# Will this change to a Trainium2 kernel pass its check?

The kernel runs 3 model parts in a row (opt, t5dec, granited) on the 8 cores of one Trainium2 chip. It is written with Tile and Bass and kept as a source tree under src/, which a build step joins into one file. The check builds it, runs it in the instruction-level simulator with the race detector on, and compares the outputs with a reference. The source before the change passes.

## The change

~~~diff
--- a/src/common/kernel.py
+++ b/src/common/kernel.py
@@ -18,7 +18,7 @@
         return self.ranks[engine.engine]
 class Layer:
     def __init__(self, k, name, out, broadcasts=False):
-        self.k, self.tc, self.nc = k, k.tc, k.nc
+        self.k, self.tc, self.nc, self.name = k, k.tc, k.nc, name
         self.ins = {key.removeprefix(name + "_"): v for key, v in k.ins.items() if key.startswith(name + "_")}
         self.out = out
         self.mem = Memory(k.arena, name)
--- a/src/common/loads.py
+++ /dev/null
@@ -1,13 +0,0 @@
-from src.common.stream import Load
-from src.common.types import P
-def runs(w, tiles):
-    return w.rearrange("(p k) c -> p k c", k=tiles)
-def blocks(w):
-    return w.rearrange("(k p) c -> p k c", p=P)
-def fill(layer, name, src, view=None, desc=None):
-    t = layer.tile(name)
-    return [Load(t, view(t) if view else t[:], src, desc)]
-def fill_parts(layer, name, srcs):
-    t = layer.tile(name)
-    return [Load(t, t[:, n], src) for n, src in enumerate(srcs)]
-
--- a/src/common/stream.py
+++ b/src/common/stream.py
@@ -1,5 +1,6 @@
 from typing import Any, NamedTuple
 from src.common.order import behind
+from src.common.types import P
 RING = 16
 class Load(NamedTuple):
     tile: Any
@@ -13,7 +14,15 @@
         self.tc, self.nc = tc, tc.nc
         self.ring = [tc.alloc_semaphore(f"stream{n}") for n in range(RING)]
         self.issued, self.depth = 0, RING
-        self.units = []
+        self.units = {}
+    def give(self, layer, units):
+        self.units[layer.name] = dict(units)
+    def take(self, layer, *names, after=(), tap=None, done=None):
+        units = [self.units[layer.name].pop(name) for name in names]
+        loads = [load for unit in units for load in unit()]
+        return self.issue(loads, after, tap, done) if loads else None
+    def advance(self, layer, count, after=()):
+        return self.take(layer, *[*self.units[layer.name]][:count], after=after)
     def issue(self, loads, after=(), tap=None, done=None):
         tc, nc = self.tc, self.nc
         turns = [self.ring[(self.issued + n) % self.depth] for n in range(len(loads))]
@@ -36,12 +45,19 @@
         for inst in after:
             behind(tc, section, inst, "the stream leaves the DMA engines to others")
         return section
-    def give(self, units):
-        self.units += units
-    def advance(self, count, after=()):
-        units, self.units = self.units[:count], self.units[count:]
-        loads = [load for unit in units for load in unit()]
-        return self.issue(loads, after) if loads else None
     def small(self, queue, out, src):
         return queue.dma_start(out=out, in_=src)
+    def finish(self):
+        left = {layer: [*units] for layer, units in self.units.items() if units}
+        assert not left, f"never loaded: {left}"
+def fill(layer, name, src, view=None, desc=None):
+    t = layer[name]
+    return [Load(t, view(t) if view else t[:], src, desc)]
+def fill_parts(layer, name, srcs, part=lambda t, n: t[:, n]):
+    t = layer[name]
+    return [Load(t, part(t, n), src) for n, src in enumerate(srcs)]
+def runs(w, tiles):
+    return w.rearrange("(p k) c -> p k c", k=tiles)
+def blocks(w):
+    return w.rearrange("(k p) c -> p k c", p=P)
 
--- a/src/granited/plan.py
+++ b/src/granited/plan.py
@@ -1,6 +1,6 @@
 from src.common.arena import need
 from src.common.exchange import Block
-from src.common.loads import blocks, fill, fill_parts, runs
+from src.common.stream import blocks, fill, fill_parts, runs
 from src.common.types import BF16, CORES, D, F32, HEAD, KT, OWN, P
 from src.granited.config import BATCH, GRP, HID, KT_PITCH, LAYERS
 STAGES = tuple(f"{part}{l}" for l in range(LAYERS) for part in ("attn", "mlp"))
@@ -58,7 +58,7 @@
             units += first + [(self.vc, l), (self.wo, l)]
             units += [(self.wgu, l, n) for n in range(4)]
             units += [(self.kc, l + 1)] * (l + 1 < LAYERS) + [(self.wd, l, a) for a in range(2)]
-        return [lambda unit=unit, args=args: unit(*args) for unit, *args in units]
+        return {f"{unit.__name__}{args}": lambda unit=unit, args=args: unit(*args) for unit, *args in units}
     def wq(self, l):
         return fill(self.g, f"wq{l}", runs(self.ins["w_q"][l], KT))
     def wkv(self, l):
--- a/src/granited/setup.py
+++ b/src/granited/setup.py
@@ -5,10 +5,10 @@
 from src.granited.plan import Units
 def start(g):
     g.batches = iter((START, *(n for row in BATCHES for n in row)))
-    g.stream.give(Units(g).in_order())
+    g.stream.give(g, Units(g).in_order())
     g.sems = {name: g.tc.alloc_semaphore(name) for name in ("turned", "copied_dve", "copied_act")}
 def advance(g, *gate):
-    g.stream.advance(next(g.batches), gate)
+    g.stream.advance(g, next(g.batches), gate)
 def load_small(g):
     angles, nat, small, queue = g.tile("angles"), g["x_nat"], g.stream.small, g.nc.scalar
     small(queue, nat[BATCH : BATCH + LAYERS, :], g.ins["g_a"][:, :])
--- a/src/main.py
+++ b/src/main.py
@@ -17,7 +17,6 @@
     "t5dec": (t5dec_plan.STAGES, t5dec_plan.TILES, t5dec_plan.BANKS),
     "granited": (granited_plan.STAGES, granited_plan.TILES, granited_plan.BANKS),
 }
-EARLY_UNITS = 5
 def input_shard_spec():
     return {f"{layer}_{name}": cut for layer, spec in SPECS.items() for name, cut in spec().items()}
 def tile_stack_opt_t5dec_granited_kernel(tc, ins, outs):
@@ -25,17 +24,16 @@
     with k.arena, tc.manual_schedule():
         t, g = Layer(k, "t5dec", outs[1], broadcasts=True), Layer(k, "granited", outs[2])
         s = opt.setup(k, outs[0], next_rows=t["x"])
-        units, sizes = t5dec_plan.first_units(t)
-        k.stream.give(units)
-        opt.run(s, sizes[:EARLY_UNITS], later=lambda: self_attention.prepare(t))
+        k.stream.give(t, t5dec_plan.units(t))
+        opt.run(s, t, t5dec_plan.FIRST.values(), later=lambda: self_attention.prepare(t))
         rows = g["x_nat"][0:BATCH, :]
         with k.exchange.block(t, t5dec_plan.BLOCK, [g["x_nat"]]):
             k.stream.depth = RING
-            k.stream.advance(len(units) - EARLY_UNITS)
             t5dec.attend(t)
             arrived = t5dec.feed_forward(t)
             granited.prepare(g, arrived)
             t5dec.finish(t, rows)
         with k.exchange.block(g, granited_plan.BLOCK):
             granited.run(g, t["res"][0:BATCH, :])
+        k.stream.finish()
 
--- a/src/opt/prompt.py
+++ b/src/opt/prompt.py
@@ -2,19 +2,17 @@
 from src.common.evacuate import evacuate
 from src.common.matmul import turn
 from src.common.norms import root_exp, root_log
-from src.common.stream import Load
 from src.common.types import ALU, BF16, KT, OWN, P
 from src.opt.config import CHUNKS
-from src.opt.weights import bulk_load
+from src.opt.weights import QUARTERS, bulk_load
 def prompt(s):
     nc, add, x = s.nc, s.plan.add, s.ins["x"]
     h_ready, prev = [], []
     for c in range(CHUNKS):
-        rows, x_full = slice(c * P, (c + 1) * P), s.tile(f"x_full{c}")
+        rows, x_full = slice(c * P, (c + 1) * P), s[f"x_full{c}"]
         loads, pieces = [], 4 if c == 0 else 1
         for i in range(pieces):
-            emit = lambda rows=rows, x_full=x_full: s.stream.issue([Load(x_full, x_full[:], x[rows, :])])
-            emit = emit if c else None
+            emit = (lambda c=c: s.stream.take(s, f"x{c}")) if c else None
             loads += [bulk_load(s, f"x.0.{c}.{i}", 2.0 / pieces, (), emit)] * (4 // pieces)
         h_ready.append(first_norm(s, c, x_full, loads))
         x_own = s.tile(f"x_own{c}")
@@ -28,21 +26,19 @@
     return h_ready, prev
 def load_and_measure(s, x_full, stats, mv):
     nc, measured = s.nc, s.tc.alloc_semaphore("measured")
-    cols = [slice(i * 512, (i + 1) * 512) for i in range(4)]
     def measure(landed):
-        for i in range(4):
+        for i, cols in enumerate(QUARTERS):
             landed(nc.vector, i)
-            nc.vector.bn_stats(stats[:, i, :], x_full[:, cols[i]])
+            nc.vector.bn_stats(stats[:, i, :], x_full[:, cols])
         nc.vector.drain()
         nc.vector.bn_aggr(mv[:], stats[:]).then_inc(measured, 1)
-    loads = [Load(x_full, x_full[:, part], s.ins["x"][0:P, part]) for part in cols]
-    return s.stream.issue(loads, tap=measure, done={(measured, 1): [x_full, stats, mv]})
+    return s.stream.take(s, "x0", tap=measure, done={(measured, 1): [x_full, stats, mv]})
 def first_norm(s, c, x_full, loads):
     nc, add = s.nc, s.plan.add
     stats, mv, rstd, xn = (s.tile(f"{name}{c}") for name in ("bn", "mv", "rstd", "x_norm"))
     quarters = []
     for i, load in enumerate(loads):
-        emit = lambda i=i: nc.vector.bn_stats(stats[:, i, :], x_full[:, i * 512 : (i + 1) * 512])
+        emit = lambda i=i: nc.vector.bn_stats(stats[:, i, :], x_full[:, QUARTERS[i]])
         quarters.append(add(f"bn.0.{c}", "DVE", 0.6, [load], emit if c else None))
     emit = lambda: nc.vector.bn_aggr(mv[:], stats[:])
     agg = add(f"aggr.0.{c}", "DVE", 0.2, quarters, emit if c else None)
--- a/src/opt/setup.py
+++ b/src/opt/setup.py
@@ -2,7 +2,6 @@
 from src.common.consts import causal
 from src.common.evacuate import evacuate
 from src.common.matmul import keep_warm
-from src.common.stream import Load
 from src.common.types import BF16, KT, OWN, P
 from src.opt.config import CHUNKS, LAYERS, MASKED, T, WARM_UP
 from src.opt.plan import N_VROWS, OWN_NORMS, VROWS
@@ -55,9 +54,9 @@
             gb.append(load(own[:, 2 * n + which, :], src, "POOL"))
     s.c_own_gb = add("gb32", "DVE", 0.1, gb, lambda: nc.vector.tensor_copy(s.own_gb32[:], own[:]), rank=-60)
     s.c_bias = []
-    for i, (name, layer) in enumerate((("b_o", 0), ("b_down", 0), ("b_o", 1), ("b_down", 1))):
-        load = Load(s.bias[i], s.bias[i][:], ins[name][layer : layer + 1, :].to_broadcast([P, OWN]))
-        s.c_bias.append(bulk_load(s, f"bias.{layer}.0.{i}", 0.25, (), lambda load=load: s.stream.issue([load])))
+    for i in range(2 * LAYERS):
+        emit = lambda i=i: s.stream.take(s, f"bias{i}")
+        s.c_bias.append(bulk_load(s, f"bias.{i // 2}.0.{i}", 0.25, (), emit))
     s.c_vcol = []
     for group in range(2):
         def columns(group=group):
--- a/src/opt/stages.py
+++ b/src/opt/stages.py
@@ -58,13 +58,13 @@
     for stats in s.stats:
         s.nc.gpsimd.memset(stats[:], 0.0)
     return s
-def run(s, next_sizes, later):
+def run(s, behind, sizes, later):
     with s.exchange.block(s, BLOCK, [s.next_rows]) as x:
+        w = Weights(s)
         setup_consts(s)
         load_vectors(s)
-        w = Weights(s)
         add_layers(s, w, Traffic(s.plan, x))
-        w.prefetch(next_sizes, [*s.users["down", 0], *s.users["qkvo", 1]], WINDOWS["next", 1])
+        w.prefetch(behind, sizes, [*s.users["down", 0], *s.users["qkvo", 1]], WINDOWS["next", 1])
         s.plan.add("later", "POOL", 2.0, s.users["up", 1], later, rank=-90)
         s.plan.trace(s.tc)
 
--- a/src/opt/weights.py
+++ b/src/opt/weights.py
@@ -1,8 +1,9 @@
 from concourse import bass
-from src.common.loads import blocks, fill, runs
+from src.common.stream import blocks, fill, fill_parts, runs
 from src.common.types import D, KT, OWN, P
-from src.opt.config import HID, PAIRS
+from src.opt.config import CHUNKS, HID, LAYERS, PAIRS
 from src.opt.plan import MATRICES
+QUARTERS = [slice(i * D // 4, (i + 1) * D // 4) for i in range(4)]
 def bulk_load(s, name, time, after, emit, lane="lane"):
     issue = s.plan.add("W" + name, "SP", 0.47, after, emit, acquire=(lane,))
     return s.plan.add("M" + name, "DMA", time, [issue], lat=2.0, release=[(issue, lane)])
@@ -12,6 +13,19 @@
     def __init__(self, s):
         self.s, self.nc, self.ins = s, s.nc, s.ins
         self.loaded, self.bases = {}, None
+        s.stream.give(s, self._units())
+    def _units(self):
+        s, x = self.s, self.ins["x"]
+        units = {"x0": lambda: fill_parts(s, "x_full0", [x[0:P, q] for q in QUARTERS], lambda t, i: t[:, QUARTERS[i]])}
+        for c in range(1, CHUNKS):
+            units[f"x{c}"] = lambda c=c: fill(s, f"x_full{c}", x[c * P : (c + 1) * P, :])
+        for i, (layer, name) in enumerate((l, n) for l in range(LAYERS) for n in ("b_o", "b_down")):
+            row = self.ins[name][layer : layer + 1, :].to_broadcast([P, OWN])
+            units[f"bias{i}"] = lambda i=i, row=row: fill(s, f"bias{i}", row)
+        for (key, layer), m in MATRICES.items():
+            for k in range(0, m.tiles, m.per_load):
+                units[f"{key}{layer}_{k}"] = lambda key=key, layer=layer, k=k: self._matrix(key, layer, k)
+        return units
     def slot(self, key, layer, k):
         n = MATRICES[key, layer].per_load
         return self.s[f"{key}{layer}_{k - k % n}"][:, k % n, :]
@@ -20,37 +34,35 @@
             b = self.nc.sync.snap(self.s.k.rank(self.nc.sync) % 2)
             self.bases = {n: [self.nc.sync.snap(side * n) for side in (b, 1 - b)] for n in (HID, OWN, D // 2)}
         return self.bases[n][slot]
-    def _source(self, key, layer, k, nk):
-        src = self.ins["w_" + key][layer]
+    def _matrix(self, key, layer, k):
+        src, nk, view = self.ins["w_" + key][layer], MATRICES[key, layer].per_load, None
         if key in "qkv" and layer == 0:
-            return runs(src, KT)[:, k : k + nk, :]
-        if key in ("o", "down"):
+            src = runs(src, KT)[:, k : k + nk, :]
+        elif key in ("o", "down"):
             n = OWN if key == "o" else HID
             slot, m = divmod(k, n // P)
-            return blocks(src[bass.ds(self._base(n, slot) + m * P, nk * P), :])
-        side, q = divmod(k // 2, PAIRS)
-        rows = src[bass.ds(self._base(D // 2, side) + q * OWN, -(-nk // 2) * OWN), :]
-        if nk == 1:
-            return rows.rearrange("(p i) f -> p i f", i=2)[:, k % 2 : k % 2 + 1, :]
-        return rows.rearrange("(q p i) f -> p q i f", p=P, i=2)
-    def _issue(self, key, layer, k):
-        nk = MATRICES[key, layer].per_load
-        src = self._source(key, layer, k, nk)
-        view = None if len(src.shape) == 3 else lambda t: t[:].rearrange("p (q i) f -> p q i f", i=2)
-        return self.s.stream.issue(fill(self.s, f"{key}{layer}_{k}", src, view))
+            src = blocks(src[bass.ds(self._base(n, slot) + m * P, nk * P), :])
+        else:
+            side, q = divmod(k // 2, PAIRS)
+            src = src[bass.ds(self._base(D // 2, side) + q * OWN, -(-nk // 2) * OWN), :]
+            if nk == 1:
+                src = src.rearrange("(p i) f -> p i f", i=2)[:, k % 2 : k % 2 + 1, :]
+            else:
+                src, view = src.rearrange("(q p i) f -> p q i f", p=P, i=2), lambda t: t[:].rearrange("p (q i) f -> p q i f", i=2)
+        return fill(self.s, f"{key}{layer}_{k}", src, view)
     def load(self, key, layer, after=(), window=None):
         m = MATRICES[key, layer]
         time = P * m.per_load * m.cols * 2 / (290e3 if window else 240e3)
         self.loaded[key, layer] = []
         for k in range(0, m.tiles, m.per_load):
-            emit = lambda k=k: self._issue(key, layer, k)
+            emit = lambda k=k: self.s.stream.take(self.s, f"{key}{layer}_{k}")
             hold = [self._milestone(window[0] + (window[1] - window[0]) * k / m.tiles)] if window else []
             name, lane = f"{key}.{layer}.0.{k}", "slow" if window else "lane"
             self.loaded[key, layer].append(bulk_load(self.s, name, time, [*after, *hold], emit, lane))
-    def prefetch(self, sizes, after, window):
+    def prefetch(self, layer, sizes, after, window):
         for n, size in enumerate(sizes):
             hold = self._milestone(window[0] + (window[1] - window[0]) * n / len(sizes))
-            emit = lambda: self.s.stream.advance(1)
+            emit = lambda: self.s.stream.advance(layer, 1)
             bulk_load(self.s, f"next.1.0.{n}", P * size / 290e3, [*after, hold], emit, "slow")
     def _milestone(self, work):
         done = 0.0
--- a/src/t5dec/cross.py
+++ b/src/t5dec/cross.py
@@ -4,10 +4,9 @@
 from src.common.norms import root_by_power
 from src.common.softmax import exp_rows, min_of_scaled
 from src.common.types import ALU, BF16, CORES, F32, HEAD, KT, P, flat
-from src.t5dec.config import DOWN_AHEAD, DOWN_BEHIND, EPS, HALF, S, UNITS_X, WARM_MIX2, WARM_U2
+from src.t5dec.config import EPS, HALF, S, UNITS_X, WARM_MIX2, WARM_U2
 from src.t5dec.ffn import residual_by_token
 from src.t5dec.memory import memory_units
-from src.t5dec.plan import down_loads, third_loads
 from src.t5dec.project import project_residual, send_square_sums
 def half(a):
     return slice(HALF * a, HALF * a + HALF)
@@ -70,7 +69,7 @@
     evacuate(nc, "DVE", out[:], ps[:])
     st.exchange.to_all(f"mix2{a}", every, flat(out), SPREAD)
 def cross_attention(st):
-    st.stream.issue(third_loads(st, DOWN_AHEAD))
+    st.stream.take(st, "ffn, second half")
     query(st, 0, 2)
     scales(st, 4)
     query(st, 1, 3)
@@ -104,6 +103,6 @@
     x2, sq = project_residual(st, "co", "wco", slots, st["o_x"], st["x1g"], st["g_m"], (2, 4), send)
     send_square_sums(st, "co", sq, 5, st["rows2"])
     copied = residual_by_token(st, x2, (0, 1))
-    st.stream.issue(down_loads(st, DOWN_BEHIND), after=[copied])
+    st.stream.take(st, "down", after=[copied])
     st.warm(WARM_U2, 3)
 
--- a/src/t5dec/plan.py
+++ b/src/t5dec/plan.py
@@ -1,9 +1,9 @@
 from src.common.arena import need
 from src.common.consts import LATER
 from src.common.exchange import Block
-from src.common.loads import fill, runs
+from src.common.stream import fill, runs
 from src.common.types import BF16, CORES, D, F32, KT, P
-from src.t5dec.config import C, DESC_BUSY, DESC_FREE, FL, HALF, HL, KF, OWN_TILES, RT, S, T
+from src.t5dec.config import C, DESC_BUSY, DESC_FREE, DOWN_AHEAD, DOWN_BEHIND, FL, HALF, HL, KF, OWN_TILES, RT, S, T
 STAGES = ("self", "units", "cross", "ffn")
 BANKS = {}
 EARLY = "opt.up1"
@@ -80,17 +80,19 @@
 def _ffn(st, n, desc):
     part = lambda src: runs(st.ins[src], KT)[:, 4 * n : 4 * n + 4, :]
     return fill(st, f"wg{n}", part("w_gate"), desc=desc) + fill(st, f"wu{n}", part("w_up"), desc=desc)
-def down_loads(st, parts):
+def _down(st, parts):
     src = runs(st.ins["w_down"], KF)
     return [load for n in parts for load in fill(st, f"wd{n}", src[:, 5 * n : 5 * n + 5, :], desc=DESC_FREE)]
-def first_units(st):
+FIRST = {"wq": 8192, "wk": 8192, "wv": 8192, "mem0": 4096, "mem1": 4096}
+def units(st):
     row, square, mem = (lambda name, of=of: of(st, name) for of in (_row, _square, _mem))
-    units = [lambda: row("g_a") + square("wq"), lambda: square("wk"), lambda: square("wv"), lambda: mem(0)]
-    units += [lambda: mem(1), lambda: square("wck"), lambda: mem(2) + row("g_c") + row("g_m"), lambda: square("wcv")]
-    units += [lambda: mem(3), lambda: square("wo"), lambda: square("wcq")]
-    return units, [8192, 8192, 8192, 4096, 4096, 8192, 4096, 8192, 4096, 8192, 8192]
-def second_loads(st):
-    return _ffn(st, 0, DESC_BUSY) + _ffn(st, 1, DESC_BUSY) + _square(st, "wco")
-def third_loads(st, parts):
-    return _ffn(st, 2, DESC_FREE) + _ffn(st, 3, DESC_FREE) + down_loads(st, parts)
+    out = {"wq": lambda: row("g_a") + square("wq"), "wk": lambda: square("wk"), "wv": lambda: square("wv")}
+    out |= {"mem0": lambda: mem(0), "mem1": lambda: mem(1)}
+    out["rest"] = lambda: (
+        square("wck") + mem(2) + row("g_c") + row("g_m") + square("wcv") + mem(3) + square("wo") + square("wcq")
+    )
+    out["ffn, first half"] = lambda: _ffn(st, 0, DESC_BUSY) + _ffn(st, 1, DESC_BUSY) + square("wco")
+    out["ffn, second half"] = lambda: _ffn(st, 2, DESC_FREE) + _ffn(st, 3, DESC_FREE) + _down(st, DOWN_AHEAD)
+    out["down"] = lambda: _down(st, DOWN_BEHIND)
+    return out
 
--- a/src/t5dec/stages.py
+++ b/src/t5dec/stages.py
@@ -3,14 +3,14 @@
 from src.t5dec.ffn import down_project, hidden
 from src.t5dec.memory import memory_units, share_tiles, start_units
 from src.t5dec.output import output
-from src.t5dec.plan import second_loads
 from src.t5dec.project import out_project
 from src.t5dec.self_attention import own_columns, self_attention
 def attend(st):
     x = st.exchange
+    st.stream.take(st, "rest")
     own_columns(st)
     self_attention(st)
-    st.stream.issue(second_loads(st))
+    st.stream.take(st, "ffn, first half")
     start_units(st)
     memory_units(st, UNITS_B)
     share_tiles(st)
~~~

## Review

The diff replaces the list in Stream.units with a dictionary per layer and adds take, which calls issue even with tap and done arguments. This read of src/common/stream.py asks how issue assigns ring semaphores, what it tells the scheduler about tiles, and what depth does to the ring.

~~~text
$ cat -n src/common/stream.py | sed -n '1,50p'
1	from typing import Any, NamedTuple
2	from src.common.order import behind
3	RING = 16
4	class Load(NamedTuple):
5	    tile: Any
6	    out: Any
7	    src: Any
8	    desc: int | None = None
9	class Section(NamedTuple):
10	    ins: Any
11	class Stream:
12	    def __init__(self, tc):
13	        self.tc, self.nc = tc, tc.nc
14	        self.ring = [tc.alloc_semaphore(f"stream{n}") for n in range(RING)]
15	        self.issued, self.depth = 0, RING
16	        self.units = []
17	    def issue(self, loads, after=(), tap=None, done=None):
18	        tc, nc = self.tc, self.nc
19	        turns = [self.ring[(self.issued + n) % self.depth] for n in range(len(loads))]
20	        self.issued += len(loads)
21	        done, total = dict(done or {}), {}
22	        for sem, load in zip(turns, loads):
23	            total[sem.name] = total.get(sem.name, 0) + 16
24	            done[sem, total[sem.name]] = [load.tile]
25	        sent = {}
26	        with tc.tile_critical(done=done, name="stream"):
27	            section = Section(tc.active_crit_inst)
28	            for sem, load in zip(turns, loads):
29	                if sent.get(sem.name):
30	                    nc.sync.wait_ge(sem, sent[sem.name])
31	                how = {} if load.desc is None else {"max_dma_last_dim": load.desc}
32	                nc.sync.dma_start(out=load.out, in_=load.src, **how).then_inc(sem, 16)
33	                sent[sem.name] = sent.get(sem.name, 0) + 16
34	            if tap:
35	                tap(lambda engine, n: engine.wait_ge(turns[n], 16))
36	        for inst in after:
37	            behind(tc, section, inst, "the stream leaves the DMA engines to others")
38	        return section
39	    def give(self, units):
40	        self.units += units
41	    def advance(self, count, after=()):
42	        units, self.units = self.units[:count], self.units[count:]
43	        loads = [load for unit in units for load in unit()]
44	        return self.issue(loads, after) if loads else None
45	    def small(self, queue, out, src):
46	        return queue.dma_start(out=out, in_=src)
~~~

Each issue opens a tile_critical, assigns ring semaphores modulo depth, and counts 16 per load within that section only. The diff also turns layer.tile(name) in fill into layer[name], and s.tile into s[...] for x_full. This read of src/common/kernel.py asks how Layer.tile and Layer indexing differ.

~~~text
$ cat -n src/common/kernel.py | sed -n '1,60p'
1	from src.common.arena import Arena, Memory
2	from src.common.consts import TILES, Constants
3	from src.common.exchange import Exchange
4	from src.common.matmul import accumulate, keep_warm
5	from src.common.stream import Stream
6	from src.common.types import P
7	class Kernel:
8	    def __init__(self, tc, ins, outs, layers):
9	        self.tc, self.nc, self.ins, self.outs = tc, tc.nc, ins, outs
10	        self.arena = Arena(tc, layers | {"const": ((), TILES, {})})
11	        self.stream = Stream(tc)
12	        self.exchange = Exchange(tc)
13	        self.const = Constants(self)
14	        self.ranks = {}
15	    def rank(self, engine):
16	        if engine.engine not in self.ranks:
17	            self.ranks[engine.engine] = engine.snap(engine.partition_id())
18	        return self.ranks[engine.engine]
19	class Layer:
20	    def __init__(self, k, name, out, broadcasts=False):
21	        self.k, self.tc, self.nc = k, k.tc, k.nc
22	        self.ins = {key.removeprefix(name + "_"): v for key, v in k.ins.items() if key.startswith(name + "_")}
23	        self.out = out
24	        self.mem = Memory(k.arena, name)
25	        self.tile, self.bank = self.mem.tile, self.mem.bank
26	        self.stream, self.exchange, self.const = k.stream, k.exchange, k.const
27	        self.each = self.exchange.sent.free if broadcasts else None
28	    def __getitem__(self, name):
29	        if name not in self.mem.tiles:
30	            self.tile(name)
31	        return self.mem[name]
32	    def mm(self, out, lhsT, rhs, start, stop):
33	        return self.accumulate(out, [(lhsT, rhs)], start, stop)
34	    def accumulate(self, out, pairs, start=True, stop=True):
35	        return accumulate(self.nc, out, pairs, start, stop, self.each)
36	    def warm(self, n, bank):
37	        keep_warm(self.nc, self.bank(bank, [P, 4 * P], name="warm"), self.const["zeros"], n)
~~~

Layer indexing calls self.tile only if the name is absent from self.mem.tiles, then reads self.mem[name]; self.tile is Memory.tile, imported from src/common/arena.py. This read asks whether Memory.tile can be called twice for one name, and how tiles are placed.

~~~text
$ cat -n src/common/arena.py | sed -n '1,80p'
1	import math
2	from typing import NamedTuple
3	from concourse import mybir
4	from src.common.types import BF16, F32
5	KIB = 1024
6	CAPACITY = 207 * KIB
7	ALIGN = 32
8	BANK = 2 * KIB
9	BANKS = 8
10	class Need(NamedTuple):
11	    shape: tuple
12	    dtype: object
13	    first: str | None
14	    last: str | None
15	    at: float | None
16	    slots: int
17	def need(shape, dtype=BF16, first=None, last=None, at=None, slots=1):
18	    return Need(tuple(shape), dtype, first, last, at, slots)
19	def slot_bytes(shape, dtype):
20	    return -(-math.prod(shape[1:]) * mybir.dt.size(dtype) // ALIGN) * ALIGN
21	def place(needs, stages):
22	    at, taken = {}, []
23	    size = {name: n.slots * slot_bytes(n.shape, n.dtype) for name, (_, _, n) in needs.items()}
24	    for name in sorted(needs, key=lambda name: (needs[name][2].at is None, -size[name])):
25	        first, last, n = needs[name]
26	        lo, hi = stages.index(first), stages.index(last)
27	        assert lo <= hi, name
28	        busy = sorted((a, b, other) for a, b, f, l, other in taken if f <= hi and lo <= l)
29	        if n.at is None:
30	            spot = 0
31	            for a, b, _ in busy:
32	                if spot + size[name] <= a:
33	                    break
34	                spot = max(spot, b)
35	        else:
36	            spot = int(n.at * KIB)
37	            clash = [other for a, b, other in busy if a < spot + size[name] and spot < b]
38	            assert not clash, f"{name} is pinned onto {clash}"
39	        assert spot + size[name] <= CAPACITY, f"no bytes left for {name}"
40	        at[name] = spot
41	        taken.append((spot, spot + size[name], lo, hi, name))
42	    return at
43	class Arena:
44	    def __init__(self, tc, layers):
45	        stages = [f"{layer}.{stage}" for layer, (own, _, _) in layers.items() for stage in own]
46	        self.needs, self.sets = {}, {}
47	        for layer, (own, needs, sets) in layers.items():
48	            for name, n in needs.items():
49	                ends = (n.first or (own or stages)[0], n.last or (own or stages)[-1])
50	                first, last = (s if "." in s else f"{layer}.{s}" for s in ends)
51	                self.needs[f"{layer}.{name}"] = (first, last, n)
52	            self.sets |= {f"{layer}.{name}": banks for name, banks in sets.items()}
53	        self.at = place(self.needs, stages)
54	        self.sbuf = tc.tile_pool(name="arena", bufs=1)
55	        self.psum = tc.psum_pool(name="banks", bufs=1)
56	    def __enter__(self):
57	        self.sbuf_pool, self.psum_pool = self.sbuf.__enter__(), self.psum.__enter__()
58	        return self
59	    def __exit__(self, *args):
60	        self.psum.__exit__(*args)
61	        self.sbuf.__exit__(*args)
62	class Memory:
63	    def __init__(self, arena, layer):
64	        self.arena, self.layer, self.tiles = arena, layer, {}
65	    def tile(self, name, shape=None):
66	        key = f"{self.layer}.{name}"
67	        n = self.arena.needs[key][2]
68	        shape = list(shape or n.shape)
69	        assert slot_bytes(shape, n.dtype) <= slot_bytes(n.shape, n.dtype), name
70	        how = dict(tag=key, bufs=n.slots) if n.slots > 1 else {}
71	        self.tiles[name] = self.arena.sbuf_pool.tile(shape, n.dtype, name=name, offset=self.arena.at[key], **how)
72	        return self.tiles[name]
73	    def bank(self, where, shape, dtype=F32, name=None):
74	        if isinstance(where, int):
75	            return self.arena.psum_pool.tile(list(shape), dtype, name=name or f"bank{where}", offset=BANK * where)
76	        first, banks = self.arena.sets[f"{self.layer}.{where}"]
77	        how = dict(tag=f"{self.layer}.{where}", bufs=banks, offset=BANK * first)
78	        return self.arena.psum_pool.tile(list(shape), dtype, name=name or where, **how)
79	    def __getitem__(self, name):
80	        return self.tiles[name]
~~~

Memory.tile makes a new tile on every call and overwrites tiles[name], so a second fill of one name got a new tile before and now would reuse the old tile object. This read of src/granited/plan.py, whose unit list becomes a dictionary, asks which names its units fill and whether any is filled twice.

~~~text
$ cat -n src/granited/plan.py | sed -n '7,86p'
7	BANKS = {"s": (0, 1), "kt": (2, 2), "mm": (4, 3), "small": (7, 1)}
8	EARLY = "t5dec.ffn"
9	def _weights():
10	    out = {}
11	    for l in range(LAYERS):
12	        before = EARLY if l == 0 else f"mlp{l - 1}"
13	        for name, width in (("wq", OWN), ("wk", HEAD), ("wv", HEAD), ("wo", OWN), ("vc", 4 * HEAD)):
14	            out[f"{name}{l}"] = need([P, KT, width], BF16, before, f"attn{l}")
15	        out[f"kc{l}"] = need([P, 64 * HEAD], BF16, f"attn{l - 1}" if l else EARLY, f"mlp{l - 1}" if l else "attn0")
16	        out |= {f"wgu{l}{n}": need([P, 2, KT // 4, HID], BF16, before, f"mlp{l}") for n in range(4)}
17	        out |= {f"wd{l}{n}": need([P, KT, OWN], BF16, f"attn{l}", f"mlp{l}") for n in range(2)}
18	    return out
19	def _sets(slots, tiles, first=None):
20	    return {name: need(shape, *dtype, first=first, slots=slots) for name, (shape, *dtype) in tiles.items()}
21	_COLUMN = ([P, 1], F32)
22	TILES = {
23	    **_weights(),
24	    "x_nat": need([BATCH + 2 * LAYERS, D], BF16, "t5dec.self", "attn0"),
25	    "xt_in": need([P, KT, BATCH], BF16, "attn0", "attn0"),
26	    **_sets(1, first=EARLY, tiles={
27	        "angles": ([1, 2, 32],), "mask": ([P, BATCH],), "ones_over_d": ([P, P],), "keep": ([P, 2, HEAD],),
28	        "swap": ([P, 2, 2, 32],), "angles_wide": ([1, 2, 4, 32],), "cos_sin": ([P, 2], F32), "rot_full": ([P, P],),
29	        "rot_q0": ([P, P],), "rot_q1": ([P, P],), "rot_k": ([P, P],), "rep_m": ([P, 4, BATCH],),
30	        "gains": ([P, KT, 2 * LAYERS],), "gain_g_a": ([P, KT, BATCH],), "gain_g_m": ([P, KT, BATCH],),
31	        "qx": ([P, BATCH * 32 + 32],), "ptx": ([P, 4, 16 * 32 + 32],), "kt": ([P, BATCH, KT_PITCH],),
32	    }),
33	    **_sets(1, {
34	        "wkv": ([P, KT, 2 * HEAD],), "xg": ([P, KT, BATCH],), "qkv": ([P, 3, BATCH],), "vrep": ([P, BATCH, GRP],),
35	        "p": ([P, 2, P],), "vxp": ([P, HEAD], F32), "mixn": ([P, HEAD],), "hid": ([P, P],), "last": ([P, 2, BATCH],),
36	        **{name: ([P, P], F32) for name in ("hz", "th", "zu")},
37	    }),
38	    **_sets(2, {
39	        "diag": ([P, BATCH], F32), "dsum": _COLUMN, "hi32": ([P, BATCH],), "lo32": ([P, BATCH],), "hi1": ([P, 1],),
40	        "lo1": ([P, 1],), "root32": ([P, BATCH], F32), "rstd32": ([P, BATCH], F32), "xr": ([P, 2, BATCH], F32),
41	        **{name: _COLUMN for name in ("root1", "rstd1", "bias", "sums", "pn", "tot", "rinv", "pr", "hr")},
42	        "x_send": ([P, 2 * BATCH],), "mix_send": ([HEAD, 2, 2 * BATCH],), "h_send": ([P, P],), "fin": ([BATCH, P, 2],),
43	    }),
44	    **_sets(1, first=EARLY, tiles={
45	        **{f"mg{l}": ([P, CORES, 2 * BATCH],) for l in range(2)}, **{f"xm{l}": ([P, KT, BATCH],) for l in range(2)},
46	        **{f"hg{l}": ([P, 2, KT * BATCH],) for l in range(2)}, **{f"xa{l}": ([P, KT, BATCH],) for l in range(2)},
47	        "out_rows": ([BATCH, D],),
48	    }),
49	}
50	BLOCK = Block(4 * LAYERS, (*(f"{name}{l}" for name in ("mg", "xm", "hg", "xa") for l in range(2)), "out_rows"))
51	class Units:
52	    def __init__(self, g):
53	        self.g, self.ins = g, g.ins
54	    def in_order(self):
55	        units = []
56	        for l in range(LAYERS):
57	            first = [(self.wq, l), (self.wkv, l)] if l else [(self.kc, 0), (self.wkv, 0), (self.wq, 0)]
58	            units += first + [(self.vc, l), (self.wo, l)]
59	            units += [(self.wgu, l, n) for n in range(4)]
60	            units += [(self.kc, l + 1)] * (l + 1 < LAYERS) + [(self.wd, l, a) for a in range(2)]
61	        return [lambda unit=unit, args=args: unit(*args) for unit, *args in units]
62	    def wq(self, l):
63	        return fill(self.g, f"wq{l}", runs(self.ins["w_q"][l], KT))
64	    def wkv(self, l):
65	        return [load for name in ("k", "v") for load in fill(self.g, f"w{name}{l}", runs(self.ins["w_" + name][l], KT))]
66	    def kc(self, l):
67	        src = self.ins["k_past"][l].rearrange("b o (q s) e -> (b o q) s e", q=4)
68	        return fill(self.g, f"kc{l}", src, lambda t: t[:].rearrange("p (s e) -> p s e", e=HEAD))
69	    def vc(self, l):
70	        src = self.ins["v_past"][l].rearrange("(b1 b2) o (p c) e -> (b2 o p) b1 (c e)", b2=2, c=4)
71	        return fill(self.g, f"vc{l}", src)
72	    def wo(self, l):
73	        return fill(self.g, f"wo{l}", blocks(self.ins["w_o"][l]))
74	    def wgu(self, l, n):
75	        rows = slice(n * KT // 4, (n + 1) * KT // 4)
76	        srcs = [runs(self.ins[name][l], KT)[:, rows, :] for name in ("w_gate", "w_up")]
77	        return fill_parts(self.g, f"wgu{l}{n}", srcs)
78	    def wd(self, l, half):
79	        return fill(self.g, f"wd{l}{half}", self.ins["w_down"][l].rearrange("(a p c) n -> a p c n", a=2, c=KT)[half])
~~~

The granited units fill distinct names per layer index, and each (unit, arguments) pair is distinct, so no dictionary key merges. Next, the diff moves Weights(s) in opt.run ahead of setup_consts and uses s.name. This read of src/opt/stages.py asks what s is, where s.bias comes from, and which loads add_layers makes.

~~~text
$ cat -n src/opt/stages.py | sed -n '1,75p'
1	from src.common.scheduler import Plan
2	from src.common.types import P
3	from src.opt.attention import attention, out_proj
4	from src.opt.config import CHUNKS, LANES, LAYERS, LOAD_SLACK, PAIRS, SLOW_LOADS, WINDOWS
5	from src.opt.layer import Opt
6	from src.opt.mlp import down, up
7	from src.opt.plan import BANKS, BLOCK, ROTATING
8	from src.opt.prompt import prompt
9	from src.opt.qkv import qkv
10	from src.opt.ranks import rank_of
11	from src.opt.setup import load_vectors, setup_consts
12	from src.opt.sums import combine
13	from src.opt.traffic import Traffic
14	from src.opt.weights import Weights
15	def store(s, c, n, arrived):
16	    rows = s.out[c * P : (c + 1) * P, :]
17	    if c == 0:
18	        dst, src = (t.rearrange("t (b f) -> t b f", b=2) for t in (rows, s.next_rows[:]))
19	    else:
20	        dst = rows.rearrange("t (b q i f) -> t i q b f", b=2, q=PAIRS, i=2)[:, n]
21	        src = s.h[c][:].rearrange("p s (q b) i f -> p (s q) b i f", b=2)[:, :, :, n]
22	    part = lambda t, b: t[:, b] if c == 0 else t[:, :, b]
23	    emit = lambda: [q.dma_start(out=part(dst, b), in_=part(src, b)) for b, q in enumerate((s.nc.sync, s.nc.scalar))]
24	    s.plan.add(f"store.1.{c}.{n}", "SP", 0.6, [arrived], emit, lat=2.0)
25	def add_layers(s, w, traffic):
26	    h_ready, prev = prompt(s)
27	    for key in "qkvo":
28	        w.load(key, 0)
29	    for layer in range(LAYERS):
30	        if layer:
31	            start, end = WINDOWS["qkvo", 1]
32	            for n, key in enumerate("qkvo"):
33	                window = [start + (end - start) * k / 4 for k in (n, n + 1)]
34	                w.load(key, layer, after=s.users["prompt"], window=window)
35	        done = [qkv(s, w, layer, c, h_ready[c]) for c in range(CHUNKS)]
36	        if layer == 0:
37	            for op in s.late_loads:
38	                op.hold = s.plan.named("K.0.0.0")
39	                op.deps.append(op.hold)
40	        if layer:
41	            w.load("up", layer, after=s.users["qkvo", 0], window=WINDOWS["up", 1])
42	        else:
43	            w.load("up", 0, window=WINDOWS["up", 0])
44	        mixed = [attention(s, layer, c, done, traffic) for c in range(CHUNKS)]
45	        post = [out_proj(s, w, layer, c, mixed[c], prev[c], traffic) for c in range(CHUNKS)]
46	        hids = [up(s, w, layer, c, post[c][0], traffic) for c in range(CHUNKS)]
47	        w.load("down", layer, after=s.users["up", 0] if layer else s.users["prompt"], window=WINDOWS["down", layer])
48	        parts = [down(s, w, layer, c, hids[c], post[c][1], traffic) for c in range(CHUNKS)]
49	        sums = [combine(s, layer, c, *parts[c], traffic) for c in range(CHUNKS)]
50	        h_ready, prev = [gathered for gathered, _ in sums], [biased for _, biased in sums]
51	    for c in range(CHUNKS):
52	        for n, arrived in enumerate(sums[c][0]):
53	            store(s, c, n, arrived)
54	def setup(k, out, next_rows):
55	    slots = ROTATING | {name: banks for name, (_, banks) in BANKS.items()} | {"s": 1, "lane": LANES, "slow": SLOW_LOADS}
56	    s = Opt(k, out, Plan(slots, rank_of, SLOW_LOADS, LOAD_SLACK), next_rows)
57	    k.stream.depth = LANES
58	    for stats in s.stats:
59	        s.nc.gpsimd.memset(stats[:], 0.0)
60	    return s
61	def run(s, next_sizes, later):
62	    with s.exchange.block(s, BLOCK, [s.next_rows]) as x:
63	        setup_consts(s)
64	        load_vectors(s)
65	        w = Weights(s)
66	        add_layers(s, w, Traffic(s.plan, x))
67	        w.prefetch(next_sizes, [*s.users["down", 0], *s.users["qkvo", 1]], WINDOWS["next", 1])
68	        s.plan.add("later", "POOL", 2.0, s.users["up", 1], later, rank=-90)
69	        s.plan.trace(s.tc)
~~~

The object s is an Opt imported from src/opt/layer.py, and lines 25 to 50 call w.load for q, k, v, o, up and down; the creation of s.bias is not shown. This read of src/opt/layer.py asks whether Opt runs the Layer constructor that will set name, and how the bias and x_full tiles come about.

~~~text
$ cat -n src/opt/layer.py | sed -n '1,60p'
1	from collections import defaultdict
2	from src.common.kernel import Layer
3	from src.common.types import KT, P
4	from src.opt.config import CHUNKS, HT, LAYERS
5	from src.opt.plan import OWN_NORMS, VROWS
6	from src.opt.weights import own_base
7	class Opt(Layer):
8	    def __init__(self, k, out, plan, next_rows):
9	        super().__init__(k, "opt", out)
10	        self.plan = plan
11	        per = lambda name, n=CHUNKS: [self[f"{name}{i}"] for i in range(n)]
12	        self.h, self.m, self.mix, self.hid, self.stats = (per(name) for name in ("h", "m", "mix", "hid", "stats"))
13	        self.stat, self.stat_t, self.h_src, self.xn, self.q_t = (per(name) for name in ("stat", "stat_t", "h_src", "xn", "q_t"))
14	        self.res = [per("res0_"), per("res1_")]
15	        self.k_t, self.v = per("k_t", LAYERS), per("v", LAYERS)
16	        self.vrow, self.vcol = per("vrow", 2), per("vcol", 2)
17	        self.mask, self.bias = self.tile("mask"), per("bias", 2 * LAYERS)
18	        self.first_gb32, self.own_gb32 = self.tile("first_gb32"), self.tile("own_gb32")
19	        self.late_loads = []
20	        self.live = {}
21	        self.users = defaultdict(list)
22	        self.own = self.q = None
23	        self.next_rows = next_rows
24	    def own_column(self):
25	        if self.own is None:
26	            self.own = self.nc.gpsimd.snap(own_base(self.k.rank(self.nc.gpsimd)))
27	        return self.own
28	    def own_pair(self):
29	        if self.q is None:
30	            self.q = self.nc.vector.snap(self.k.rank(self.nc.vector) // 2)
31	        return self.q
32	    def vec(self, name, layer, k):
33	        group, at, rows = VROWS[name]
34	        at += layer * rows + k
35	        return self.vcol[group][:, at : at + 1]
36	    def h_tile(self, layer, c, k):
37	        if layer == 0:
38	            return self[f"x_full{c}"][:, k * P : (k + 1) * P]
39	        return self.h[c][:, k // HT, k % HT // 2, k % 2, :]
40	    def norm_vec(self, kind, layer, which, i):
41	        return self.own_gb32[:, 2 * OWN_NORMS.index((kind, layer)) + which, i : i + 1]
42	def halves(s, name, dur, h_ready, loads, mm, split):
43	    if not split:
44	        op = s.plan.add(name, "PE", dur, [*h_ready, *loads], lambda: mm(range(KT)), acquire=("acc",))
45	        return op, op
46	    first = s.plan.add(f"{name}.0", "PE", dur / 2, [h_ready[0], *loads], lambda: mm(range(HT)), acquire=("acc",))
47	    return first, s.plan.add(f"{name}.1", "PE", dur / 2, [first, h_ready[1]], lambda: mm(range(HT, KT)))
~~~

This grep over src asks where x_full, bias tiles, LAYERS, CHUNKS, MATRICES, START, BATCHES and LANES are defined or used.

~~~text
$ grep -rnE 'x_full|\bbias\{|"bias|s\.bias\b|LAYERS =|CHUNKS =|MATRICES|\bSTART\b|BATCHES|LANES =|advance\(|DOWN_AHEAD =|DOWN_BEHIND =|\.name\b' src
src/main.py:34:            k.stream.advance(len(units) - EARLY_UNITS)
src/common/evacuate.py:7:        how = {k: v for k, v in (("bias", bias), ("scale", scale)) if v is not None}
src/common/stream.py:23:            total[sem.name] = total.get(sem.name, 0) + 16
src/common/stream.py:24:            done[sem, total[sem.name]] = [load.tile]
src/common/stream.py:29:                if sent.get(sem.name):
src/common/stream.py:30:                    nc.sync.wait_ge(sem, sent[sem.name])
src/common/stream.py:33:                sent[sem.name] = sent.get(sem.name, 0) + 16
src/common/stream.py:41:    def advance(self, count, after=()):
src/common/order.py:4:    tc.add_manual_dep(later.ins, earlier.ins.name, mybir.DependencyInfo(kind, mybir.DependencyReason.DATA), reason=why)
src/common/order.py:6:    tc.declare_no_dep(inst.ins, other.ins.name, reason=why)
src/common/order.py:9:        self.tc, self.name, self.why = tc, name, why
src/common/order.py:11:        self.tc.add_to_no_dep_group(self.name, inst.ins)
src/common/order.py:13:        self.tc.declare_no_dep(inst.ins, group=self.name, reason=self.why)
src/common/scheduler.py:4:        self.name, self.eng, self.dur, self.emit = name, eng, dur, emit
src/common/scheduler.py:23:        return next(op for op in self.ops if op.name == name)
src/t5dec/config.py:24:DOWN_AHEAD, DOWN_BEHIND = (0, 1, 2), (3, 4, 5, 6, 7)
src/t5dec/plan.py:56:        **{f"cs_pT{n}": ([P, 8, P],) for n in range(4)}, **{f"cs_{name}": ([P, 4], F32) for name in ("bias", "sum")},
src/build.py:29:            out.add(n.name)
src/build.py:31:            out |= {(a.asname or a.name).split(".")[0] for a in n.names}
src/build.py:37:            if isinstance(n, (ast.ExceptHandler, ast.MatchAs, ast.MatchStar)) and n.name:
src/build.py:38:                out.add(n.name)
src/build.py:45:        self.name, self.text = name, path_of(name).read_text()
src/build.py:51:            ours = ours or isinstance(n, ast.Import) and any(a.name.split(".")[0] == "src" for a in n.names)
src/build.py:59:                            sys.exit(f"{path_of(name)}:{n.lineno}: write 'import {a.name} as x'")
src/build.py:60:                        self.modules[a.asname] = a.name
src/build.py:61:                    elif path_of(f"{n.module}.{a.name}").exists():
src/build.py:62:                        self.modules[a.asname or a.name] = f"{n.module}.{a.name}"
src/build.py:64:                        self.names[a.asname or a.name] = (n.module, a.name, n.lineno)
src/build.py:72:            return self.name, self.prefix + name
src/build.py:74:            sys.exit(f"{at}: {self.name} has no name {name}")
src/build.py:76:        return load(module).resolve(there, f"{path_of(self.name)}:{line}")
src/build.py:85:        at = f"{path_of(self.name)}:{getattr(n, 'lineno', 0)}"
src/build.py:101:                    short = (a.asname or a.name).split(".")[0]
src/build.py:102:                    if a.asname or "." not in a.name:
src/build.py:103:                        self.edits.append((a.lineno, a.col_offset, a.end_col_offset, f"{a.name} as {self.prefix}{short}"))
src/build.py:105:                        self.edits.append((a.lineno, a.col_offset, a.end_col_offset, f"{a.name}, {short} as {self.prefix}{short}"))
src/build.py:110:        if isinstance(n, (ast.FunctionDef, ast.AsyncFunctionDef, ast.ClassDef)) and not local(n.name) and n.name in self.own:
src/build.py:112:            self.edit(n.lineno, line.index(n.name.encode(), line.index(b"class " if isinstance(n, ast.ClassDef) else b"def ", n.col_offset) + 4), n.name, self.prefix + n.name)
src/build.py:201:    Path("lines_" + target.name + ".json").write_text(json.dumps(where))
src/build.py:202:    print(f"{target.name}: {len(order)} modules, {len(out)} lines")
(85 lines in all)
~~~

Opt runs the Layer constructor with name "opt" and already creates bias0 onward through self[...], so fill finds the same bias tiles; the grep was cut at 40 lines and showed neither LAYERS nor the granited batches, so those stay open. This read of src/t5dec/plan.py, where the diff regroups units, asks which tile names _mem, _row and _square fill and their slots.

~~~text
$ cat -n src/t5dec/plan.py | sed -n '7,86p'
7	STAGES = ("self", "units", "cross", "ffn")
8	BANKS = {}
9	EARLY = "opt.up1"
10	def _stages(first, last, tiles):
11	    return {name: need(shape, *dtype, first=first, last=last) for name, (shape, *dtype) in tiles.items()}
12	def _weights(first, last, names, at):
13	    return {name: need([P, KT, C], BF16, first, last, at + 8 * n) for n, name in enumerate(names)}
14	TILES = {
15	    **_weights(EARLY, "self", ("wq", "wk", "wv"), 64),
16	    **{f"mem{n}": need([P, D], BF16, EARLY, "units", 88 + 4 * n) for n in range(2)},
17	    "g_a_row": need([1, D], BF16, EARLY, "self"),
18	    **{f"mem{n}": need([P, D], BF16, "self", "units", 88 + 4 * n) for n in range(2, OWN_TILES)},
19	    **_weights("self", "units", ("wck",), 104),
20	    **_weights("self", "cross", ("wcv",), 112),
21	    **_weights("self", "units", ("wo",), 120),
22	    **_weights("self", "cross", ("wcq",), 0),
23	    "g_c_row": need([1, C], BF16, "self", "units"),
24	    "g_m_row": need([1, C], BF16, "self", "units"),
25	    "x": need([P, D], BF16, "opt.attn0", "self"),
26	    "mask": need([P, 2, P], BF16, LATER, "self"),
27	    **_stages("self", "self", {
28	        "g_a": ([P, KT], F32),
29	        **{f"{name}": ([P, 1], F32) for name in ("ssq1", "rs1", "scale1")}, "rsb1": ([P, T], F32),
30	        "qsT": ([P, 2, T],), "ksT": ([P, 2, T],), "vs": ([P, C],),
31	        "ss_bias": ([P, HL], F32), "ss_sum": ([P, HL], F32), "ss_p": ([P, HL, P],), "ss_pT": ([P, HL, T],),
32	        "ss_rinv": ([P, HL], F32), "ss_rb": ([P, HL, 32], F32), "ss_rq": ([P, T], F32),
33	    }),
34	    **_stages("self", "units", {
35	        "xs": ([P, C],), "ss_mix": ([P, 2, T],),
36	        "mix1_all": ([P, KT, T],), **{f"memT{n}": ([P, KT, P],) for n in (4, 5)},
37	    }),
38	    **_stages("self", "cross", {
39	        "hT": ([P, KT, T],), "kT": ([P, 2, S],), "u1_all": ([P, KT, T],), "rows1": ([CORES, T], F32),
40	        "mix2_all": ([P, 2, KT, HALF],), **{f"memT{n}": ([P, KT, P],) for n in (6, 7)},
41	    }),
42	    **_stages("self", "ffn", {
43	        "u2_all": ([P, KT, T],), "rows2": ([CORES, T], F32), "hid_all": ([P, KF, T],), "outg": ([P, CORES, C],),
44	    }),
45	    **_stages("units", "units", {
46	        **{f"memT{n}": ([P, KT, P],) for n in range(OWN_TILES)}, "xsT": ([P, 2, T],), "x0g": ([P, 2, T], F32),
47	        "o_u": ([P, 2, T],), "o_sq": ([P, 2, T],),
48	    }),
49	    **_stages("units", "cross", {
50	        "g_c": ([P, 2], F32), "g_m": ([P, 2], F32), "v": ([P, RT, C],), "wco": ([P, KT, C],),
51	        "o_x": ([P, 2, T], F32), "o_row": ([1, T], F32), "x1g": ([P, 2, T], F32),
52	    }),
53	    **_stages("units", "ffn", {f"{name}{n}": ([P, 4, FL],) for n in (0, 1) for name in ("wg", "wu")}),
54	    **_stages("cross", "cross", {
55	        **{f"qcT{a}": ([P, 2, HALF],) for a in range(2)}, **{f"cs_p{n}": ([P, S],) for n in range(4)},
56	        **{f"cs_pT{n}": ([P, 8, P],) for n in range(4)}, **{f"cs_{name}": ([P, 4], F32) for name in ("bias", "sum")},
57	        **{name: ([P, 2], F32) for name in ("rs2_ms", "rs2", "scale2", "scale2n", "cs_rinv0", "cs_rinv1")},
58	        **{f"cs_mixed{a}": ([P, 2, 64],) for a in range(2)}, "co_sq": ([P, 2, T],),
59	    }),
60	    **_stages("cross", "ffn", {
61	        **{f"{name}{n}": ([P, 4, FL],) for n in (2, 3) for name in ("wg", "wu")},
62	        **{f"wd{n}": ([P, 5, C],) for n in range(8)}, **{f"cs_mix{a}": ([P, 2, HALF],) for a in range(2)},
63	        "co_x": ([P, 2, T], F32), "co_u": ([P, 2, T],), "co_row": ([1, T], F32), "x2n": ([P, C], F32),
64	    }),
65	    **_stages("ffn", "ffn", {
66	        **{f"{name}{n}": ([P, T], F32) for n in range(5) for name in ("gs", "gl", "us")},
67	        **{f"hid{n}": ([P, T],) for n in range(5)}, "rs3_ms": ([P, 1], F32), "rs3": ([P, 1], F32),
68	        "rsb3": ([P, T], F32),
69	    }),
70	    "res": need([P, C], BF16, "ffn", "granited.attn0"),
71	}
72	RECEIVED = ("mix1_all", "u1_all", "rows1", "mix2_all", "u2_all", "rows2", "hid_all", "outg")
73	BLOCK = Block(22, (*RECEIVED, *(f"memT{OWN_TILES + n}" for n in range(OWN_TILES))))
74	def _row(st, name, desc=DESC_BUSY):
75	    return fill(st, name + "_row", st.ins[name].rearrange("(o c) -> o c", o=1), desc=desc)
76	def _square(st, name, desc=DESC_BUSY):
77	    return fill(st, name, runs(st.ins["w_" + name[1:]], KT), desc=desc)
78	def _mem(st, n):
79	    return fill(st, f"mem{n}", st.ins["mem"][P * n : P * n + P, :], desc=DESC_BUSY)
80	def _ffn(st, n, desc):
81	    part = lambda src: runs(st.ins[src], KT)[:, 4 * n : 4 * n + 4, :]
82	    return fill(st, f"wg{n}", part("w_gate"), desc=desc) + fill(st, f"wu{n}", part("w_up"), desc=desc)
83	def down_loads(st, parts):
84	    src = runs(st.ins["w_down"], KF)
85	    return [load for n in parts for load in fill(st, f"wd{n}", src[:, 5 * n : 5 * n + 5, :], desc=DESC_FREE)]
86	def first_units(st):
~~~

Lines 74 to 85 fill distinct one-slot names, mem0 to mem3 and wd0 to wd7 among them, so no t5dec name is filled twice. The final assertion needs every granited unit taken; this grep over src/granited asks for START, BATCHES, LAYERS, every advance and start, and every direct tile access to a weight name.

~~~text
$ grep -rnE 'START|BATCHES|LAYERS\b.*=|batches|advance\(|\bstart\(|(tile\(|g\[)f?"(w|kc|vc)|common.loads|stream\.|\(.*\), \(.*\),$' src/granited
src/granited/stages.py:8:    start(g)
src/granited/stages.py:10:    advance(g, gate)
src/granited/config.py:2:LAYERS = 3
src/granited/config.py:7:START = 6
src/granited/config.py:8:BATCHES = ((2, 3, 3, 3), (2, 3, 3, 3), (2, 3, 99, 0))
src/granited/mlp.py:14:            out, w = ps[32 * q : 32 * q + 32], g[f"wgu{l}{part}"][:, :, row, q::4]
src/granited/mlp.py:29:    advance(g, gate)
src/granited/mlp.py:44:                w = g[f"wd{l}{a}"][:, ch, part::2]
src/granited/mlp.py:47:        advance(g, last)
src/granited/setup.py:4:from src.granited.config import BATCH, BATCHES, LAYERS, START
src/granited/setup.py:6:def start(g):
src/granited/setup.py:7:    g.batches = iter((START, *(n for row in BATCHES for n in row)))
src/granited/setup.py:8:    g.stream.give(Units(g).in_order())
src/granited/setup.py:10:def advance(g, *gate):
src/granited/setup.py:11:    g.stream.advance(next(g.batches), gate)
src/granited/setup.py:13:    angles, nat, small, queue = g.tile("angles"), g["x_nat"], g.stream.small, g.nc.scalar
src/granited/setup.py:68:    t, row = g.tile("gain_" + name), layer + (LAYERS if name == "g_m" else 0)
src/granited/plan.py:3:from src.common.loads import blocks, fill, fill_parts, runs
src/granited/attention.py:12:    mm, wq, wkv = g.nc.tensor.matmul, g[f"wq{l}"], g["wkv"]
src/granited/attention.py:56:    ps, ptx, vc = g.bank("mm", [P, HEAD], F32), g["ptx"], g[f"vc{l}"]
src/granited/attention.py:113:    advance(g, gate)
src/granited/attention.py:118:    ps, wo = g.bank("mm", [P, 2, BATCH], F32), g[f"wo{l}"]
src/granited/attention.py:123:    advance(g, last)
src/granited/keys.py:4:    nc, tc, kc = g.nc, g.tc, g[f"kc{l}"]
src/granited/keys.py:27:    t = g.tile("wkv")
src/granited/keys.py:28:    evacuate(g.nc, "ACT", t[:, :, 0:HEAD], g[f"wk{l}"][:])
src/granited/keys.py:30:    copy(t[:, :, HEAD:], g[f"wv{l}"][:])
~~~

START 6 plus rows 11, 11 and 2 + 3 make 33, and plan.py lines 56 to 60 list 12 + 11 + 10 = 33 units for LAYERS = 3, so granited is emptied if each batch is drawn. This grep over src/opt asks for LAYERS, CHUNKS, MATRICES, x_full, bias needs and every remaining use of Load or the stream.

~~~text
$ grep -rnE '^(LAYERS|CHUNKS|LANES|SLOW_LOADS|PAIRS|HID|MATRICES)|Matrix\(|MATRICES|x_full|"bias|\bLoad\b|stream|load_and_measure|late_loads|own_base|per_load|^import|^    \("' src/opt
src/opt/stages.py:37:            for op in s.late_loads:
src/opt/stages.py:57:    k.stream.depth = LANES
src/opt/config.py:3:HID = 8192 // CORES
src/opt/config.py:4:LAYERS = 2
src/opt/config.py:5:CHUNKS = T // P
src/opt/config.py:9:PAIRS = CORES // 2
src/opt/config.py:12:    ("up", 0): (1, 17),
src/opt/config.py:13:    ("down", 0): (20, 39),
src/opt/config.py:14:    ("qkvo", 1): (48, 53),
src/opt/config.py:15:    ("up", 1): (62, 95),
src/opt/config.py:16:    ("down", 1): (95, 125),
src/opt/config.py:17:    ("next", 1): (101, 125),
src/opt/config.py:21:LANES = 8
src/opt/config.py:22:SLOW_LOADS = 3
src/opt/layer.py:6:from src.opt.weights import own_base
src/opt/layer.py:17:        self.mask, self.bias = self.tile("mask"), per("bias", 2 * LAYERS)
src/opt/layer.py:19:        self.late_loads = []
src/opt/layer.py:26:            self.own = self.nc.gpsimd.snap(own_base(self.k.rank(self.nc.gpsimd)))
src/opt/layer.py:38:            return self[f"x_full{c}"][:, k * P : (k + 1) * P]
src/opt/setup.py:5:from src.common.stream import Load
src/opt/setup.py:34:        op = add("vec", eng, dur, (), lambda: s.stream.small(queue, out, src()), lat=lat, rank=rank)
src/opt/setup.py:36:            s.late_loads.append(op)
src/opt/setup.py:59:        load = Load(s.bias[i], s.bias[i][:], ins[name][layer : layer + 1, :].to_broadcast([P, OWN]))
src/opt/setup.py:60:        s.c_bias.append(bulk_load(s, f"bias.{layer}.0.{i}", 0.25, (), lambda load=load: s.stream.issue([load])))
src/opt/plan.py:9:class Matrix(NamedTuple):
src/opt/plan.py:13:    per_load: int
src/opt/plan.py:16:MATRICES = {
src/opt/plan.py:17:    ("q", 0): Matrix(0, KT, OWN, 8, "attn0", "attn0"),
src/opt/plan.py:18:    ("k", 0): Matrix(8, KT, OWN, 8, "attn0", "attn0"),
src/opt/plan.py:19:    ("v", 0): Matrix(16, KT, OWN, 8, "attn0", "attn0"),
src/opt/plan.py:20:    ("o", 0): Matrix(24, 4, D // 2, 2, "attn0", "attn0"),
src/opt/plan.py:21:    ("up", 0): Matrix(32, KT, HID, 1, "attn0", "mlp0"),
src/opt/plan.py:22:    ("down", 0): Matrix(64, KT, D // 2, 1, "mlp0", "mlp0"),
src/opt/plan.py:23:    ("q", 1): Matrix(96, KT, OWN, 4, "mlp0", "attn1"),
src/opt/plan.py:24:    ("k", 1): Matrix(104, KT, OWN, 4, "mlp0", "attn1"),
src/opt/plan.py:25:    ("v", 1): Matrix(112, KT, OWN, 4, "mlp0", "attn1"),
src/opt/plan.py:26:    ("o", 1): Matrix(120, 4, D // 2, 2, "mlp0", "attn1"),
src/opt/plan.py:27:    ("up", 1): Matrix(0, KT, HID, 1, "mlp0", "up1"),
src/opt/plan.py:28:    ("down", 1): Matrix(32, KT, D // 2, 1, "attn1", "down1"),
src/opt/plan.py:38:    for (key, layer), m in MATRICES.items():
(67 lines in all)
~~~

LAYERS = 2 gives bias0 to bias3, and all twelve MATRICES keys match the w.load calls of stages.py; LANES is 8. The prompt lines were cut off. This grep over src asks which other code still uses removed names or Stream methods, and where t5dec touches a weight tile.

~~~text
$ grep -rnE 'common\.loads|third_loads|second_loads|down_loads|first_units|stream\.(issue|give|advance|units|depth)|EARLY_UNITS|(st|t|self)(\[|\.tile\()f?"(w[qkvocgud]|mem[0-9{]|g_._row)|weight_tile|opt\.run' src
src/main.py:20:EARLY_UNITS = 5
src/main.py:28:        units, sizes = t5dec_plan.first_units(t)
src/main.py:29:        k.stream.give(units)
src/main.py:30:        opt.run(s, sizes[:EARLY_UNITS], later=lambda: self_attention.prepare(t))
src/main.py:33:            k.stream.depth = RING
src/main.py:34:            k.stream.advance(len(units) - EARLY_UNITS)
src/t5dec/stages.py:6:from src.t5dec.plan import second_loads
src/t5dec/stages.py:13:    st.stream.issue(second_loads(st))
src/t5dec/self_attention.py:81:    pairs = [(st["hT"][:, k, :], st["wv"][:, k, :]) for k in range(KT)]
src/t5dec/cross.py:10:from src.t5dec.plan import down_loads, third_loads
src/t5dec/cross.py:17:        w = st["wcq"][:, :, P * ct : P * ct + P]
src/t5dec/cross.py:73:    st.stream.issue(third_loads(st, DOWN_AHEAD))
src/t5dec/cross.py:107:    st.stream.issue(down_loads(st, DOWN_BEHIND), after=[copied])
src/t5dec/plan.py:4:from src.common.loads import fill, runs
src/t5dec/plan.py:83:def down_loads(st, parts):
src/t5dec/plan.py:86:def first_units(st):
src/t5dec/plan.py:92:def second_loads(st):
src/t5dec/plan.py:94:def third_loads(st, parts):
src/t5dec/plan.py:95:    return _ffn(st, 2, DESC_FREE) + _ffn(st, 3, DESC_FREE) + down_loads(st, parts)
src/t5dec/memory.py:21:    slots = st[f"mem{n}"][:].rearrange("r (d k) -> r k d", k=KT)
src/t5dec/memory.py:36:        w = st["wck"][:, k, P * ct : P * ct + P]
src/t5dec/memory.py:44:    pairs = [(st[f"memT{j}"][:, k, :], st["wcv"][:, k, :]) for k in ks]
src/t5dec/ffn.py:47:            w = st[f"wd{k // 5}"][:, k % 5, P * h : P * h + P]
src/opt/stages.py:57:    k.stream.depth = LANES
src/opt/setup.py:60:        s.c_bias.append(bulk_load(s, f"bias.{layer}.0.{i}", 0.25, (), lambda load=load: s.stream.issue([load])))
src/opt/prompt.py:16:            emit = lambda rows=rows, x_full=x_full: s.stream.issue([Load(x_full, x_full[:], x[rows, :])])
src/opt/prompt.py:39:    return s.stream.issue(loads, tap=measure, done={(measured, 1): [x_full, stats, mv]})
src/opt/weights.py:2:from src.common.loads import blocks, fill, runs
src/opt/weights.py:40:        return self.s.stream.issue(fill(self.s, f"{key}{layer}_{k}", src, view))
src/opt/weights.py:53:            emit = lambda: self.s.stream.advance(1)
src/granited/setup.py:8:    g.stream.give(Units(g).in_order())
src/granited/setup.py:11:    g.stream.advance(next(g.batches), gate)
src/granited/plan.py:3:from src.common.loads import blocks, fill, fill_parts, runs
~~~

The grep showed only edited lines using the removed names, and t5dec weight accesses that are readers by index. x_full0's unit can be popped just once. This read of src/opt/prompt.py asks how often load_and_measure runs and whether x_full tiles are made only through the edited line.

~~~text
$ cat -n src/opt/prompt.py | sed -n '7,66p'
7	from src.opt.config import CHUNKS
8	from src.opt.weights import bulk_load
9	def prompt(s):
10	    nc, add, x = s.nc, s.plan.add, s.ins["x"]
11	    h_ready, prev = [], []
12	    for c in range(CHUNKS):
13	        rows, x_full = slice(c * P, (c + 1) * P), s.tile(f"x_full{c}")
14	        loads, pieces = [], 4 if c == 0 else 1
15	        for i in range(pieces):
16	            emit = lambda rows=rows, x_full=x_full: s.stream.issue([Load(x_full, x_full[:], x[rows, :])])
17	            emit = emit if c else None
18	            loads += [bulk_load(s, f"x.0.{c}.{i}", 2.0 / pieces, (), emit)] * (4 // pieces)
19	        h_ready.append(first_norm(s, c, x_full, loads))
20	        x_own = s.tile(f"x_own{c}")
21	        def own(x_own=x_own, rows=rows):
22	            return s.stream.small(nc.gpsimd, x_own[:], x[rows, bass.ds(s.own_column(), OWN)])
23	        a = add(f"xown.0.{c}", "POOL", 1.0, (), own, lat=5.0)
24	        s.late_loads.append(a)
25	        emit = lambda c=c, x_own=x_own: nc.vector.tensor_tensor(s.res[1][c][:], x_own[:], s.bias[0][:], op=ALU.add)
26	        s.users["prompt"].append(add(f"xb.0.{c}", "DVE", 0.3, [a, s.c_bias[0]], emit, rank=-20))
27	        prev.append(s.users["prompt"][-1])
28	    return h_ready, prev
29	def load_and_measure(s, x_full, stats, mv):
30	    nc, measured = s.nc, s.tc.alloc_semaphore("measured")
31	    cols = [slice(i * 512, (i + 1) * 512) for i in range(4)]
32	    def measure(landed):
33	        for i in range(4):
34	            landed(nc.vector, i)
35	            nc.vector.bn_stats(stats[:, i, :], x_full[:, cols[i]])
36	        nc.vector.drain()
37	        nc.vector.bn_aggr(mv[:], stats[:]).then_inc(measured, 1)
38	    loads = [Load(x_full, x_full[:, part], s.ins["x"][0:P, part]) for part in cols]
39	    return s.stream.issue(loads, tap=measure, done={(measured, 1): [x_full, stats, mv]})
40	def first_norm(s, c, x_full, loads):
41	    nc, add = s.nc, s.plan.add
42	    stats, mv, rstd, xn = (s.tile(f"{name}{c}") for name in ("bn", "mv", "rstd", "x_norm"))
43	    quarters = []
44	    for i, load in enumerate(loads):
45	        emit = lambda i=i: nc.vector.bn_stats(stats[:, i, :], x_full[:, i * 512 : (i + 1) * 512])
46	        quarters.append(add(f"bn.0.{c}", "DVE", 0.6, [load], emit if c else None))
47	    emit = lambda: nc.vector.bn_aggr(mv[:], stats[:])
48	    agg = add(f"aggr.0.{c}", "DVE", 0.2, quarters, emit if c else None)
49	    if c == 0:
50	        loads[0].deps[0].emit = lambda: load_and_measure(s, x_full, stats, mv)
51	    ln = lambda: root_log(nc, rstd[:], mv[:, 1:2], s.const["eps5"][:])
52	    ln = add(f"ln.0.{c}", "ACT", 0.2, [agg, s.c_table, s.c_small], ln)
53	    ex = add(f"ex.0.{c}", "ACT", 0.1, [ln], lambda: root_exp(nc, rstd[:]))
54	    emit = lambda: nc.vector.tensor_scalar(xn[:], x_full[:], mv[:, 0:1], rstd[:], ALU.subtract, ALU.mult)
55	    apply = add(f"xn.0.{c}", "DVE", 0.75, [ex], emit)
56	    done = []
57	    for grp in range(4):
58	        where, eng, dur = ("t", "ACT", 0.35) if grp % 2 else ("acc", "DVE", 0.25)
59	        def turned(grp=grp, where=where):
60	            s.live["n", c, grp] = ps = s.bank(where, [P, 4, P], BF16)
61	            turn(nc, ps, (xn[:, grp * 4 + i :: KT] for i in range(4)), s.const["ident"][:])
62	        t = add(f"xT.0.{c}", "PE", 0.4, [apply, s.c_ident], turned, acquire=(where,))
63	        s.users["prompt"].append(t)
64	        for i in range(4):
65	            def scale(k=grp * 4 + i, grp=grp, i=i, eng=eng):
66	                g, b = (s.first_gb32[:, which, k : k + 1] for which in range(2))
~~~

The last read showed one call site in that file for load_and_measure, line 50, attached to one operation, and x_full made at line 13, so x0 is likely taken once. The question is whether the kernel passes with the dictionary of units and the indexed tiles.

## Verdict

1. The change keys loads by layer and name, lets fill reuse layer[name] instead of calling layer.tile, and asserts at the end that all units were taken. Stream.issue, with its ring semaphores, keeps its code.
2. Stale tile: Memory.tile (arena.py 65-72) makes a new tile per call, so a repeated fill would now reuse an old one. granited/plan.py 56-79 and t5dec/plan.py 74-85 fill distinct names. bias0 to bias3 exist from layer.py 17, and x_full comes from the edited prompt.py 13, so load and reader share one tile.
3. Order: "rest" carries the same loads in the same sequence as units 5 to 10, issued first in attend after depth becomes RING. FIRST lists the five units that opt prefetches. The cross and ffn loads keep their places.
4. Semaphore counts: each issue gets the same load list, so turns and depth (LANES, then RING) repeat the old assignment. x0 keeps four loads, the tap and done; the quarters stay 512 columns wide if D is 2048, which was not printed.
5. Leftovers: granited has 12 + 11 + 10 = 33 units; 6 + 11 + 11 + 2 + 3 = 33, and the next batch of 99 takes none. The twelve MATRICES keys match the loads in stages.py 27-47.
6. Still open: the renaming in build.py was not read through, and that each planned operation emits once is likely. The heaviest risk, the stale tile, comes out closed on the lines read.

Forecast: passes.

## The check

~~~text
tile_stack_opt_t5dec_granited.py: 49 modules, 2524 lines
Relative error of output 0 in the simulator: 5.267e-03
Relative error of output 1 in the simulator: 6.729e-03
Relative error of output 2 in the simulator: 7.735e-03
1 passed
~~~

## What the pass rests on

The kernel passed. Its safety likely rests most on fill looking up layer[name], since layer.py line 17 holds bias tiles before their load. This grep over lib/concourse asks how a second tile at the same offset treats the first one, and what releases it.

~~~text
$ grep -rnE 'manual_schedule|offset: int|released|def tile\(|waiting for tile slot|after.*release|uninitialized' lib/concourse
(library or docs, not printed)
~~~

The grep pointed to lib/concourse/tile_rust.pyi, where line 111 declares the pool's tile call and line 128 its offset argument; the release rule was not shown. This read there asks what a fresh tile at a fixed offset waits for and what becomes of the old tile.

~~~text
$ cat -n lib/concourse/tile_rust.pyi | sed -n '105,180p'
(library or docs, not printed)
~~~

Lines 105 to 180 of that stub declare the pool methods and say nothing of when a tile's bytes pass to another tile. This grep over docs asks where the rules for release, fixed offsets and readers of an older tile are described.

~~~text
$ grep -rnE 'offset=|releas|deadlock|older tile|still (be )?(read|used)|uninitialized' docs
(library or docs, not printed)
~~~

The grep pointed to docs/trainium-docs/programming-models/02-tile.md, from line 48 on, on tiles with an offset. This read there asks what happens between an earlier tile and a later one written on the same bytes.

~~~text
$ cat -n docs/trainium-docs/programming-models/02-tile.md | sed -n '46,66p'
(library or docs, not printed)
~~~

Lines 48 to 66 of that page let tiles with an offset overlap, make a tile's first write wait for the last use of whatever tiles were written there before, and stop the compile at an instruction reading one of two overlapping tiles while writing the other. This grep over src/opt asks which lines read s.bias.

~~~text
$ grep -rnE '\.bias\b|\["bias|bias\{' src/opt
src/opt/sums.py:51:    emit = lambda: nc.vector.tensor_tensor(s.res[1][c][:], s.res[1][c][:], s.bias[2 * layer + 2][:], op=ALU.add)
src/opt/layer.py:17:        self.mask, self.bias = self.tile("mask"), per("bias", 2 * LAYERS)
src/opt/setup.py:58:        emit = lambda i=i: s.stream.take(s, f"bias{i}")
src/opt/plan.py:60:        **{f"bias{i}": ([P, OWN],) for i in range(2 * LAYERS)}, "own_gb": ([P, 6, 2],), "own_gb32": ([P, 6, 2], F32),
src/opt/prompt.py:23:        emit = lambda c=c, x_own=x_own: nc.vector.tensor_tensor(s.res[1][c][:], x_own[:], s.bias[0][:], op=ALU.add)
src/opt/attention.py:80:    emit = lambda: nc.vector.tensor_tensor(s.res[0][c][:], s.res[0][c][:], s.bias[2 * layer + 1][:], op=ALU.add)
src/opt/weights.py:24:            units[f"bias{i}"] = lambda i=i, row=row: fill(s, f"bias{i}", row)
~~~

The grep showed s.bias read at src/opt/prompt.py line 23, src/opt/attention.py line 80 and src/opt/sums.py line 51, each through the objects that layer.py line 17 makes. This patch at weights.py line 24 makes a new tile for each bias load; does the check then report a bad read?

The lookup layer[name] in fill makes the bias loads write the tile objects that Opt keeps in s.bias. Memory.tile instead creates a second tile on the same bytes. If the unit calls s.tile first, fill finds the new tile and the DMA writes there, while prompt.py line 23, attention.py line 80 and sums.py line 51 still read the first, never loaded tile. The bytes were last written through another tensor, so the simulator's check of reads should fail the kernel, likely at the first bias add.

~~~diff
--- a/src/opt/weights.py
+++ b/src/opt/weights.py
@@ -21,7 +21,7 @@
             units[f"x{c}"] = lambda c=c: fill(s, f"x_full{c}", x[c * P : (c + 1) * P, :])
         for i, (layer, name) in enumerate((l, n) for l in range(LAYERS) for n in ("b_o", "b_down")):
             row = self.ins[name][layer : layer + 1, :].to_broadcast([P, OWN])
-            units[f"bias{i}"] = lambda i=i, row=row: fill(s, f"bias{i}", row)
+            units[f"bias{i}"] = lambda i=i, row=row: (s.tile(f"bias{i}"), fill(s, f"bias{i}", row))[1]
         for (key, layer), m in MATRICES.items():
             for k in range(0, m.tiles, m.per_load):
                 units[f"{key}{layer}_{k}"] = lambda key=key, layer=layer, k=k: self._matrix(key, layer, k)
~~~

Bad read: the build likely succeeds, and the simulator likely stops at a vector add that reads bias0 through the old tile, reporting uninitialized or potentially conflicting bytes.

~~~text
tile_stack_opt_t5dec_granited.py: 49 modules, 2524 lines
E   AssertionError: Releasing unallocated Tile BassTileRelease(name='I-27270', opcode='TileRelease', engine=EngineType.SP, debug=OpDebugInfo(op_name=None, tensorizer_id=None, filename='test_sim_stack_opt_t5dec_granited.py', lineno=865, bass_funcname='test_tile_stack_opt_t5dec_granited', kernel_name='test_tile_stack_opt_t5dec_granited:timed_kernel', ant_traceback='  File "test_sim_stack_opt_t5dec_granited.py", line 1161, in test_tile_stack_opt_t5dec_granited\n    _rtest()\n  File "test_sim_stack_opt_t5dec_granited.py", line 865, in test_tile_stack_opt_t5dec_granited\n    with tile.TileContext(nc) as tc:\n  File "concourse/tile.py", line 1739, in __exit__\n    super().__exit__(*args)\n', ant_layer='timed_kernel', ant_annotation=None), ins=(), outs=(), descendants=None, sync_info=SyncInfo(on_wait=[], on_update=[]), bass_sim_breakpoint=False, bass_priority=0, bass_only_on_cores=None, bass_expected_issue_ns=None, bass_issue_order_token=None, bass_scheduled_tick=None, b
1 failed
~~~

## Why

In the version that passed, fill in src/common/stream.py looks tiles up as layer[name]. The loads of bias0 to bias3 therefore write the objects that Opt put in s.bias at src/opt/layer.py line 17, which prompt.py, attention.py and sums.py read. With the patch at src/opt/weights.py line 24, which made a second tile for each bias load, the check failed. That run bears out the bias tiles alone; the other streamed tiles and the dictionary of units were not isolated.

The forecast slipped in expecting a bad read in the simulator: the printed error is "Releasing unallocated Tile". The printed part does not name the tile, likely an s.bias tile that no load wrote.

In these runs, bias loads into the tile objects their readers held passed, and bias loads into second tiles of the same names failed.

Read before the verdict: src/common/stream.py:1-50, src/common/kernel.py:1-60, src/common/arena.py:1-80, src/granited/plan.py:7-86, src/opt/stages.py:1-75, src/opt/layer.py:1-60, src/t5dec/plan.py:7-86, src/opt/prompt.py:7-66.
